# Will this change to a Trainium2 kernel pass its check?

The kernel runs 3 model parts in a row (nemotron, olmoe, olmo) on the 8 cores of one Trainium2 chip. It is written with Tile and Bass and kept as a source tree under src/, which a build step joins into one file. The check builds it, runs it in the instruction-level simulator with the race detector on, and compares the outputs with a reference. The source before the change passes.

## The change

~~~diff
--- a/src/nemotron/loads.py
+++ b/src/nemotron/loads.py
@@ -1,7 +1,7 @@
 from src.common.base import BF16, F32, N_CORES
 from src.common.stream import SHORT, Load, cut, rows_of
 from src.nemotron.config import D, FF_T, HEADS, KT, NEXT_D, NO, ROT, RUNS, SPAN, T, TH, TQ, XB, XC
-BETWEEN = 4
+BETWEEN = 6
 def by_partition(w):
     return w.rearrange("(b p c) f -> p b c f", b=XB, p=128)
 def load_inputs(L, make_identities, ones_under):
@@ -59,6 +59,6 @@
     beside = [up_proj(L, k, (0,), SHORT) for k in range(BETWEEN, RUNS)]
     behind_x2 = [up_proj(L, k, (1, 2), 2304) for k in range(RUNS)]
     loads = sum(beside + behind_x2 + [down_proj(L, g) for g in range(2)], [])
-    L.stream.load("n_second", loads[:-2], behind)
-    L.last_loads = loads[-2:]
+    L.stream.load("n_second", loads[:-1], behind)
+    L.last_load = loads[-1]
 
--- a/src/olmoe/loads.py
+++ b/src/olmoe/loads.py
@@ -32,7 +32,7 @@
 def load_first(L, last, behind):
     L.w = {}
     loads = qkv_loads(L)
-    L.stream.load("e_first", [*last, *loads[:1]], behind)
+    L.stream.load("e_first", [last, *loads[:1]], behind)
     L.ahead = loads[1:]
 def load_ahead(L, behind):
     L.stream.load("e_ahead", L.ahead + out_loads(L) + half_loads(L, 0, "w_gate"), behind)
--- a/src/schedule.py
+++ b/src/schedule.py
@@ -59,7 +59,7 @@
     e.x = e.sb.x.tile([NEXT_T, NEXT_D], BF16, "e_x")
     with n.xchg.block("sum", (*n_down.make_room(n), e.x), n_down.TRANSFERS, own_sends=True):
         n_down.send_next(n)
-        e_loads.load_first(e, n.last_loads, n.xchg.sent(n.parts))
+        e_loads.load_first(e, n.last_load, n.xchg.sent(n.parts))
         n_finish.own_centers(n, e.ownsel)
         n_finish.open_next(n)
         rest = n_down.Rest(n)
~~~

## Review

The diff changes BETWEEN from 4 to 6 and replaces last_loads by last_load, moving one load from e_first into n_second. This look asks where BETWEEN, last_load, the stream loads and the four block names n_second, n_first, e_first and e_ahead appear across src.

~~~text
$ grep -rnE 'BETWEEN|last_load|n_second|n_first|e_first|e_ahead|stream\.load|up_proj|down_proj|load_first|load_ahead' src
src/nemotron/start.py:7:from src.nemotron.loads import load_first, load_inputs
src/nemotron/start.py:18:    load_first(L)
src/nemotron/loads.py:4:BETWEEN = 4
src/nemotron/loads.py:43:def up_proj(L, k, tiles, piece=None):
src/nemotron/loads.py:48:def down_proj(L, g):
src/nemotron/loads.py:53:def load_first(L):
src/nemotron/loads.py:55:    L.stream.load("n_first", k_q_v(L) + norm2_gains(L) + out_proj(L))
src/nemotron/loads.py:57:    L.stream.load("n_between", sum([up_proj(L, k, (0,), SHORT) for k in range(BETWEEN)], []), behind)
src/nemotron/loads.py:59:    beside = [up_proj(L, k, (0,), SHORT) for k in range(BETWEEN, RUNS)]
src/nemotron/loads.py:60:    behind_x2 = [up_proj(L, k, (1, 2), 2304) for k in range(RUNS)]
src/nemotron/loads.py:61:    loads = sum(beside + behind_x2 + [down_proj(L, g) for g in range(2)], [])
src/nemotron/loads.py:62:    L.stream.load("n_second", loads[:-2], behind)
src/nemotron/loads.py:63:    L.last_loads = loads[-2:]
src/schedule.py:62:        e_loads.load_first(e, n.last_loads, n.xchg.sent(n.parts))
src/schedule.py:69:        e_loads.load_ahead(e, n.xchg.sent(e.x))
src/olmoe/rows.py:14:    L.stream.load("e_gate_1", half_loads(L, 1, "w_gate"))
src/olmoe/loads.py:32:def load_first(L, last, behind):
src/olmoe/loads.py:35:    L.stream.load("e_first", [*last, *loads[:1]], behind)
src/olmoe/loads.py:37:def load_ahead(L, behind):
src/olmoe/loads.py:38:    L.stream.load("e_ahead", L.ahead + out_loads(L) + half_loads(L, 0, "w_gate"), behind)
src/olmoe/loads.py:40:    L.stream.load("e_up_1", half_loads(L, 1, "w_up"))
src/olmoe/loads.py:43:    L.stream.load("e_down_ahead", down_loads(L, L.sb.w_down_ahead, range(AHEAD)))
src/olmoe/loads.py:45:    L.stream.load("e_down", down_loads(L, L.sb.w_down, range(AHEAD, XT)))
src/olmoe/loads.py:47:    L.stream.load("e_rest", half_loads(L, 0, "w_up"))
src/olmo/loads.py:26:    L.stream.load("o_early_keys", keys(L, L.sb.keys, 0, BEFORE_X))
src/olmo/loads.py:29:    L.stream.load("o_keys", loads + keys(L, L.sb.last_keys, NG - 2, NG), behind)
src/olmo/loads.py:31:    L.stream.load("o_values", cache_loads(L, L.sb.values, "v_past", range(NG)))
src/olmo/loads.py:45:    L.stream.load("o_gate_up", loads)
src/olmo/loads.py:65:    L.stream.load("o_down", every)
~~~

The grep put BETWEEN at src/nemotron/loads.py lines 4, 57 and 59, with its loads under block n_between, and last_loads at line 63 and src/schedule.py:62. This look asks what each load writes, into which tile, in which pieces, and what the behind argument is.

~~~text
$ cat -n src/nemotron/loads.py | sed -n '1,64p'
1	from src.common.base import BF16, F32, N_CORES
2	from src.common.stream import SHORT, Load, cut, rows_of
3	from src.nemotron.config import D, FF_T, HEADS, KT, NEXT_D, NO, ROT, RUNS, SPAN, T, TH, TQ, XB, XC
4	BETWEEN = 4
5	def by_partition(w):
6	    return w.rearrange("(b p c) f -> p b c f", b=XB, p=128)
7	def load_inputs(L, make_identities, ones_under):
8	    nc, ins, work = L.nc, L.ins, L.sb.work
9	    L.x = [L.sb.x.tile([TH + 1, 2, D // XB], BF16, f"x{b}") for b in range(XB)]
10	    L.b_row = work.tile([128, D // XB], BF16, "b_row")
11	    nc.vector.memset(L.b_row[:].bitcast(F32), 0.0)
12	    make_identities(L)
13	    ones = [ones_under(L, 0, nc.vector), ones_under(L, 1, nc.gpsimd)]
14	    x = ins["x"].rearrange("(a p) (b f) -> b p a f", p=TH, b=XB)
15	    L.g1 = work.tile([128, KT], BF16, "g1")
16	    g_a = ins["g_a"][:].rearrange("(b p c) -> p b c", b=XB, p=128)
17	    gain = Load(L.g1, g_a, L.g1[:].rearrange("p (b c) -> p b c", b=XB))
18	    first, second = (Load(L.x[b], x[b], L.x[b][0:TH]) for b in range(XB))
19	    L.stream.single(first, ones)
20	    L.stream.single(gain)
21	    L.stream.single(second, ones)
22	    L.trig = work.tile([2 * TQ, T // TQ, ROT], BF16, "trig")
23	    loads = [Load(L.b_row, ins["b_a"][:].rearrange("(b f) -> b f", b=XB), L.b_row[0:XB])]
24	    for i, name in enumerate(("cos", "sin")):
25	        loads.append(Load(L.trig, ins[name].rearrange("(q s) f -> q s f", q=TQ), L.trig[i * TQ : (i + 1) * TQ]))
26	    L.stream.small("n_vectors", loads)
27	def k_q_v(L):
28	    loads = []
29	    for name, n in (("w_k", XC), ("w_q", 4), ("w_v", XC)):
30	        for b in range(XB):
31	            some, slices = cut(L.sb.w_qkv, f"{name}{b}", by_partition(L.ins[name])[:, b], [n] * (XC // n))
32	            loads += some
33	            L.w.setdefault(name, []).extend(slices)
34	    return loads
35	def out_proj(L):
36	    wo = L.ins["w_o"].rearrange("(r h p) f -> h p r f", r=N_CORES, h=HEADS)
37	    loads, L.w["w_o"] = zip(*(cut(L.sb.w_o, f"wo{h}", wo[h], [N_CORES]) for h in range(HEADS)))
38	    return sum(loads, [])
39	def norm2_gains(L):
40	    L.gb2 = L.sb.work.tile([128, 2, SPAN], BF16, "gb2")
41	    src = lambda name: L.ins[name][:].rearrange("(p m) -> p m", m=SPAN)
42	    return [Load(L.gb2, src(name), L.gb2[:, i]) for i, name in enumerate(("g_m", "b_m"))]
43	def up_proj(L, k, tiles, piece=None):
44	    n, m = len(tiles), NO * k + tiles[0]
45	    loads, slices = cut(L.sb.w_up, f"wu{m}", rows_of(L.ins["w_up"], SPAN)[:, m : m + n], [n], piece)
46	    L.w["w_up"] |= {(tile, k): one for tile, one in zip(tiles, slices)}
47	    return loads
48	def down_proj(L, g):
49	    wd = L.ins["w_down"].rearrange("(i p) f -> p i f", p=128)
50	    columns, tiles = (slice(NEXT_D, D), [3, 3, 3]) if g else (slice(0, NEXT_D), [3, 3, 2, 1])
51	    loads, L.w["w_down", g] = cut(L.sb.w_down, f"wd{g}", wd[:, :, columns], tiles)
52	    return loads
53	def load_first(L):
54	    L.w = {"w_up": {}}
55	    L.stream.load("n_first", k_q_v(L) + norm2_gains(L) + out_proj(L))
56	def load_between(L, behind):
57	    L.stream.load("n_between", sum([up_proj(L, k, (0,), SHORT) for k in range(BETWEEN)], []), behind)
58	def load_second(L, behind):
59	    beside = [up_proj(L, k, (0,), SHORT) for k in range(BETWEEN, RUNS)]
60	    behind_x2 = [up_proj(L, k, (1, 2), 2304) for k in range(RUNS)]
61	    loads = sum(beside + behind_x2 + [down_proj(L, g) for g in range(2)], [])
62	    L.stream.load("n_second", loads[:-2], behind)
63	    L.last_loads = loads[-2:]
~~~

src/nemotron/loads.py lines 43-63 showed that BETWEEN moves up_proj tile 0 loads for k=4 and 5 to n_between, and that down_proj group 1 likely supplies the last loads. Following stream.load, SHORT and cut: how does the stream choose queues, pieces and semaphores, and what does behind order?

~~~text
$ cat -n src/common/stream.py | sed -n '1,80p'
1	from typing import Any, NamedTuple
2	from src.common.base import BF16, KIB
3	from src.common.order import hold, let_go
4	BESIDE = 2 * KIB
5	SHORT = 768
6	class Load(NamedTuple):
7	    tile: Any
8	    source: Any
9	    part: Any = None
10	    piece: int | None = None
11	    def start(self, queue):
12	        kw = {} if self.piece is None else {"max_dma_last_dim": self.piece}
13	        return queue.dma_start(out=self.tile[:] if self.part is None else self.part, in_=self.source, **kw)
14	def cut(area, name, source, sizes, piece=None):
15	    loads, slices, at = [], [], 0
16	    for n in sizes:
17	        tile = area.tile([source.shape[0], n, *source.shape[2:]], BF16, f"{name}_{at}")
18	        loads.append(Load(tile, source[:, at : at + n], piece=piece))
19	        slices += [tile[:, i] for i in range(n)]
20	        at += n
21	    return loads, slices
22	def rows_of(weight, k):
23	    return weight.rearrange("(p k) n -> p k n", k=k)
24	class Stream:
25	    LANES = 8
26	    def __init__(self, tc):
27	        self.tc, self.nc = tc, tc.nc
28	        self.lanes = [tc.alloc_semaphore(f"lane{k}") for k in range(self.LANES)]
29	        self.loads, self.last = 0, {}
30	    def load(self, name, loads, after=()):
31	        done, count = {}, {}
32	        with self.tc.tile_critical(name=f"load_{name}", done=done) as section:
33	            for load in loads:
34	                lane = self.lanes[self.loads % self.LANES]
35	                self.loads += 1
36	                if before := count.get(lane, 0):
37	                    self.nc.sync.wait_ge(lane, before)
38	                count[lane] = before + 16
39	                load.start(self.nc.sync).then_inc(lane, 16)
40	                done[lane, count[lane]] = [load.tile]
41	                self.last[lane] = load.tile
42	        for one in after:
43	            hold(self.tc, section, one, "DMA engines reserved for an exchange")
44	    def single(self, load, beside=()):
45	        inst = load.start(self.nc.sync)
46	        for one in beside:
47	            let_go(self.tc, inst, one, "they write other partitions")
48	    def small(self, name, loads):
49	        sem = self.tc.alloc_semaphore(f"small_{name}")
50	        tiles = list({id(load.tile): load.tile for load in loads}.values())
51	        with self.tc.tile_critical(name=f"small_{name}", done={(sem, 16 * len(loads)): tiles}):
52	            for load in loads:
53	                load.start(self.nc.scalar).then_inc(sem, 16)
54	    def landed(self):
55	        return list(self.last.values())
~~~

src/common/stream.py lines 25-43 showed eight lanes shared by the loads of all load() calls, counts restarting at zero in each section, and behind turned into hold. src/schedule.py:62 is the hunk: where do load_between, load_second and load_first stand against the exchanges, and what do they hold behind?

~~~text
$ cat -n src/schedule.py | sed -n '20,90p'
20	from src.olmo.plan import BANKS as O_BANKS
21	from src.olmo.project import project as o_project
22	from src.olmo.scores import all_scores, early_keys
23	from src.olmo.values import mix
24	from src.olmoe import attend as e_attend
25	from src.olmoe import finish as e_finish
26	from src.olmoe import loads as e_loads
27	from src.olmoe import prepare as e_prepare
28	from src.olmoe.down import down as e_down
29	from src.olmoe.experts import expand as e_expand
30	from src.olmoe.experts import gather as e_gather
31	from src.olmoe.overflow import overflow
32	from src.olmoe.plan import BANKS as E_BANKS
33	from src.olmoe.rows import TRANSFERS, make_room, rows, share
34	WARM_X2, WARM_X = 4, 18
35	def run(p):
36	    n = Layer(p, "nemotron", p.outs[0], N_BANKS, warm_cols=128)
37	    e = Layer(p, "olmoe", p.outs[1], E_BANKS)
38	    o = Layer(p, "olmo", p.outs[2], O_BANKS)
39	    rest = nemotron(p.arena.enter, n, e)
40	    olmoe(p.arena.enter, n, e, o, rest)
41	    olmo(p.arena.enter, n, e, o, p)
42	def nemotron(enter, n, e):
43	    enter("n.start")
44	    n_start(n)
45	    enter("n.attend")
46	    n_attend(n)
47	    enter("n.project")
48	    sent = n_project(n)
49	    enter("n.up")
50	    n_loads.load_second(n, [sent])
51	    n.c.fill_rest()
52	    e_prepare.load_small_inputs(e)
53	    e_prepare.make_constants(e)
54	    n_finish.make_selectors(n)
55	    n_expand(n)
56	    enter("n.down")
57	    e_prepare.finish_constants(e)
58	    n_finish.fill_selectors(n)
59	    e.x = e.sb.x.tile([NEXT_T, NEXT_D], BF16, "e_x")
60	    with n.xchg.block("sum", (*n_down.make_room(n), e.x), n_down.TRANSFERS, own_sends=True):
61	        n_down.send_next(n)
62	        e_loads.load_first(e, n.last_loads, n.xchg.sent(n.parts))
63	        n_finish.own_centers(n, e.ownsel)
64	        n_finish.open_next(n)
65	        rest = n_down.Rest(n)
66	        rest.add_below_next()
67	        enter("n.finish")
68	        n_finish.sum_next(n, e.x, e.rowsel)
69	        e_loads.load_ahead(e, n.xchg.sent(e.x))
70	    return rest
71	def olmoe(enter, n, e, o, rest):
72	    enter("e.attend")
73	    room = (*e_attend.make_room(e), *make_room(e), *n_down.make_rest_room(n))
74	    with e.xchg.block("rows", room, TRANSFERS + n_down.REST_TRANSFERS + 1, own_sends=True):
75	        rest.add_right()
76	        e_prepare.spread_input_gain(e)
77	        rest.add_below()
78	        e_attend.start(e)
79	        e_attend.attend(e, rest.send)
80	        n_finish.store_next(n, e.x)
81	        enter("e.rows")
82	        rows(e)
83	        enter("e.share")
84	        share(e)
85	        enter("e.late")
86	        e.xchg.settle("rows")
87	    enter("e.overflow")
88	    overflow(e)
89	    e_loads.load_rest_of_up(e)
90	    n_finish.sum_rest(n, e.rowsel)
~~~

src/schedule.py showed phases entered in turn, load_second after n_project in n.up and e load_first in n.down inside block sum; it did not show load_between. Tiles w_up and w_down from the hunk come from L.sb areas: where does the plan of the n layer place them, in which phases, and beside what?

~~~text
$ cat -n src/nemotron/plan.py | sed -n '1,60p'
1	from src.common.arena import LOW, MID, R1, R2, R3, SIDE, Span
2	from src.common.base import KIB
3	AREAS = {
4	    "w_up": Span(LOW, 54 * KIB, "n.start", "n.up"),
5	    "w_qkv": Span(SIDE, 30 * KIB, "n.start", "n.attend"),
6	    "w_o": Span(R3, 18 * KIB, "n.start", "n.project"),
7	    "w_down": Span(MID, 54 * KIB, "n.up", "n.down"),
8	    "x": Span(R2, 12 * KIB, "n.start", "n.attend"),
9	    "u": Span(LOW + 54 * KIB, 9984, "n.attend", "n.attend"),
10	    "work": Span(MID, 54 * KIB, "n.start", "n.project"),
11	    "mix_all": Span(MID + 54 * KIB, 9216, "n.attend", "n.project"),
12	    "x2_all": Span(LOW + 54 * KIB, 9216, "n.project", "n.up"),
13	    "norm2": Span(SIDE, 16 * KIB, "n.project", "n.up"),
14	    "tail": Span(SIDE + 24 * KIB, 8 * KIB, "n.project", "n.up"),
15	    "hid": Span(LOW + 56 * KIB, 3456, "n.hidden", "n.hidden"),
16	    "part": Span(MID + 54 * KIB, 9216, "n.down", "n.finish"),
17	    "recv": Span(R3, 4096, "n.down", "n.finish"),
18	    "recv_late": Span(R2 + 6144, 5120, "n.down", "e.overflow"),
19	    "x2_rows": Span(R2, 6144, "n.project", "e.overflow"),
20	    "x_rows": Span(LOW + 60 * KIB, 4096, "n.finish", "n.finish"),
21	    "late_rows": Span(R3 + 4096, 5120, "e.overflow", "e.finish"),
22	    "keep": Span(R1, 4096, "n.start", "e.overflow"),
23	}
24	BANKS = {
25	    "warm": 7, "warm_mix": 2, "warm_x2": 6,
26	    "c_row": 6, "xT": (0, 1, 2, 3, 4, 5, 6), "b_a": 7, "tabs": 3, "rstd": 3, "rep": (0, 4),
27	    "kk": 7, "z": (5, 6, 4), "zv": 2, "kr": 2, "vp": 3, "gt": (1, 7, 3, 3),
28	    "s": (1, 0, 7), "pT": (1, 0, 7), "o": (5, 6, 3), "cb": 4,
29	    "gb2": 3, "x2": (3, 4, 6), "sums": 5, "x2_rows": (7, 0), "tot": 7,
30	    "up": (0, 1, 2, 5, 6), "down": (3, 4, 7, 6, 0, 1, 6, 7, 5), "c_own": 2, "sum": (3, 4, 5, 2), "late_sum": (5, 6, 7),
31	}
~~~

src/nemotron/plan.py:4 and 7 placed w_up from n.start to n.up and w_down from n.up to n.down, so the earlier k=4 and k=5 loads stay in the same area. Where is load_between called, and what is RUNS set to?

~~~text
$ grep -rnE 'load_between|RUNS\b|^SPAN|SPAN, |def hold|hold\(|landed|def sent|TRANSFERS|LANES|lanes\b|\.last\b|let_go\(|def let_go|def settle|settle\(' src
src/nemotron/down.py:5:TRANSFERS = 2
src/nemotron/down.py:6:REST_TRANSFERS = 2
src/nemotron/config.py:21:SPAN, RUNS = 24, 8
src/nemotron/norm2.py:4:from src.nemotron.config import D, EPS, FF_T, NO, RUNS, T, TH
src/nemotron/norm2.py:8:    L.h2 = L.sb.norm2.tile([128, NO, RUNS, 208], BF16, "h2")
src/nemotron/norm2.py:9:    L.g2 = L.sb.keep.tile([128, NO, RUNS], F32, "g2")
src/nemotron/norm2.py:13:    for k, n in ((k, n) for k in range(RUNS) for n in tiles):
src/nemotron/project.py:6:from src.nemotron.loads import load_between
src/nemotron/project.py:30:    load_between(L, [keep_warm(L, 26)])
src/nemotron/gathered.py:3:from src.nemotron.config import RUNS, T
src/nemotron/gathered.py:16:        sizes = {"k": RUNS} if self.pattern == BY_SENDER else None
src/nemotron/up.py:4:from src.nemotron.config import FF_T, NO, RUNS, T
src/nemotron/up.py:20:    order = [(0, k) for k in range(RUNS)] + [(n, k) for k in range(RUNS) for n in range(1, NO)]
src/nemotron/finish.py:10:TRANSFERS = 1
src/nemotron/loads.py:3:from src.nemotron.config import D, FF_T, HEADS, KT, NEXT_D, NO, ROT, RUNS, SPAN, T, TH, TQ, XB, XC
src/nemotron/loads.py:56:def load_between(L, behind):
src/nemotron/loads.py:59:    beside = [up_proj(L, k, (0,), SHORT) for k in range(BETWEEN, RUNS)]
src/nemotron/loads.py:60:    behind_x2 = [up_proj(L, k, (1, 2), 2304) for k in range(RUNS)]
src/schedule.py:33:from src.olmoe.rows import TRANSFERS, make_room, rows, share
src/schedule.py:60:    with n.xchg.block("sum", (*n_down.make_room(n), e.x), n_down.TRANSFERS, own_sends=True):
src/schedule.py:74:    with e.xchg.block("rows", room, TRANSFERS + n_down.REST_TRANSFERS + 1, own_sends=True):
src/schedule.py:86:        e.xchg.settle("rows")
src/schedule.py:96:    with e.xchg.block("hidden", room, e_finish.TRANSFERS + n_finish.TRANSFERS + 1, own_sends=True):
src/schedule.py:117:        e.xchg.settle("hidden")
src/schedule.py:120:    with o.xchg.block("olmo", room, o_finish.TRANSFERS + 1, own_sends=True):
src/schedule.py:137:        p.settle(read=(o.row_b,), written=(o.ss_mine, o.z_mine, o.d_mine, o.v_new))
src/common/layer.py:14:    def settle(self, read=(), written=()):
src/common/layer.py:16:        landed = [*self.stream.landed(), *self.xchg.landed, *read]
src/common/layer.py:17:        sp.keepalive_nop([sp.lower_ap(t[:]) for t in landed])
src/common/arena.py:25:    def holds(self, stage):
src/common/arena.py:26:        return STAGES.index(self.first) <= STAGES.index(stage) <= STAGES.index(self.last)
src/common/stream.py:25:    LANES = 8
src/common/stream.py:28:        self.lanes = [tc.alloc_semaphore(f"lane{k}") for k in range(self.LANES)]
src/common/stream.py:29:        self.loads, self.last = 0, {}
src/common/stream.py:34:                lane = self.lanes[self.loads % self.LANES]
src/common/stream.py:41:                self.last[lane] = load.tile
src/common/stream.py:43:            hold(self.tc, section, one, "DMA engines reserved for an exchange")
src/common/stream.py:47:            let_go(self.tc, inst, one, "they write other partitions")
src/common/stream.py:54:    def landed(self):
src/common/stream.py:55:        return list(self.last.values())
(54 lines in all)
~~~

The grep found load_between at src/nemotron/project.py:30, held behind keep_warm(L, 26), and RUNS as 8 with SPAN 24 at src/nemotron/config.py:21. In project.py, what exchange, matmuls and queues surround that section, which two more loads of the same size now join?

~~~text
$ cat -n src/nemotron/project.py | sed -n '1,60p'
1	from src.common.base import ALU, BF16, F32, N_CORES
2	from src.common.pe import accumulate, copy_by, keep_warm, side_by_side
3	from src.common.token_rows import RUN, TR
4	from src.nemotron.config import D, HEADS, LATE, NO, T, TH, X2_ROWS, X2_STEP
5	from src.nemotron.gathered import BY_SENDER, Gathered
6	from src.nemotron.loads import load_between
7	from src.nemotron.norm2 import gains2
8	WARM_MIX = 22
9	def project(L):
10	    L.own.read()
11	    gains2(L)
12	    project_out(L)
13	    first, last = (Gathered(L.sb.x2_all, f"x2_all{k}", n, BY_SENDER) for k, n in enumerate((1, 2)))
14	    L.x2_all = [first.part(0), last.part(0), last.part(1)]
15	    L.part = L.sb.keep.tile([2 * N_CORES, 2, T], BF16, "part")
16	    L.x2_rows = L.sb.x2_rows.tile([X2_ROWS, D], BF16, "x2_rows")
17	    L.nc.gpsimd.memset(L.x2_rows[:].bitcast(F32), 0.0)
18	    with L.xchg.block("x2", (first.tile, last.tile, L.part, L.x2_rows), 5):
19	        x2c, done = send_x2(L, first, last)
20	        send_x2_rows(L, x2c)
21	    return done
22	def columns(ap, n):
23	    return ap[:, n::NO]
24	def project_out(L):
25	    nc = L.nc
26	    L.x2_ps = [L.ps("x2") for _ in range(NO)]
27	    for n, ps in enumerate(L.x2_ps):
28	        own = (columns(L.x_own[:, a], n) for a in range(2))
29	        side_by_side(nc, ps, TH, ((one, L.c.ident[:, 0:TH]) for one in own), stop=False)
30	    load_between(L, [keep_warm(L, 26)])
31	    for h, n in ((0, 0), (0, 1), (0, 2), (1, 0), (2, 0), (1, 1), (2, 1), (1, 2), (2, 2)):
32	        if (h, n) == (1, 0):
33	            keep_warm(L, WARM_MIX)
34	        pairs = ((columns(w, n), L.mix_all[h](r)) for r, w in enumerate(L.w["w_o"][h]))
35	        each = L.xchg.reader(L.mix_all[h].tile)
36	        accumulate(nc, L.x2_ps[n][:, 0:T], pairs, start=False, stop=h == HEADS - 1, each=each, skip_group_check=True)
37	def send_x2(L, first, last):
38	    nc, work = L.nc, L.sb.work
39	    tiles = [work.tile([128, n, T], BF16, f"x2c{k}") for k, n in enumerate((1, 2))]
40	    x2c = [tiles[0][:, 0], tiles[1][:, 0], tiles[1][:, 1]]
41	    sq = work.tile([128, NO, T], BF16, "x2sq")
42	    sums = L.ps("sums")
43	    for n, ps in enumerate(L.x2_ps):
44	        done = nc.vector.tensor_tensor(out=x2c[n], in0=ps[:, 0:T], in1=L.c_bc[:], op=ALU.add)
45	        if n != 1:
46	            (first, last)[n // 2].gather(L, tiles[n // 2])
47	    for n in range(NO):
48	        nc.vector.tensor_tensor(out=sq[:, n, :], in0=x2c[n], in1=x2c[n], op=ALU.mult)
49	        for i, src in enumerate((x2c[n], sq[:, n, :])):
50	            nc.tensor.matmul(
51	                sums[:, 0:T], lhsT=L.unit_cols[:, i, :], rhs=src, start=n + i == 0, stop=n == NO - 1,
52	                skip_group_check=True,
53	            )
54	    hilo = work.tile([2, 2, T], BF16, "hilo")
55	    nc.scalar.copy(out=hilo[:, 0, :], in_=sums[0:2, 0:T])
56	    nc.vector.tensor_tensor(out=hilo[:, 1, :], in0=sums[0:2, 0:T], in1=hilo[:, 0, :], op=ALU.subtract)
57	    L.xchg.gather(L.part[:], hilo[:], "R p a f -> S (R p) a f")
58	    return x2c, done
59	def send_x2_rows(L, x2c):
60	    for k, (tokens, rows) in enumerate(((slice(0, 128), slice(0, TR)), (slice(128, T), slice(TR, TR + LATE)))):
~~~

src/nemotron/project.py:30-36 showed n_between held behind keep_warm and followed by the w_o matmuls that read mix_all through the exchange. Open hazards: lane counts across sections (src/common/stream.py:31-41), w_down over work bytes, a cycle through hold, and matmul waits. What does Tile's tile_critical do with done and with semaphores used again?

~~~text
$ grep -rnE 'tile_critical|done=|critical.*sem|sem.*critical' docs
(library or docs, not printed)
~~~

The grep pointed to docs/trainium-docs/programming-models/02-tile.md lines 118-160, where line 147 says values count from section entry so that sections may share a semaphore. Does a section wait, before its first increment, for increments and tiles of earlier sections, and does sharing a lane order one section behind another?

~~~text
$ cat -n docs/trainium-docs/programming-models/02-tile.md | sed -n '116,168p'
(library or docs, not printed)
~~~

Lines 147-157 answered for sections with done=: counts start at section entry, an increment on a listed semaphore waits for the previous section's count on it, and body accesses wait for earlier work on their tensors. Open from src/nemotron/plan.py:7 and 10: w_down replaces work, whose x2c tiles an exchange sends. How are sends, own_sends and hold tracked?

~~~text
$ grep -rnE 'own_sends|local_sem|def sent|def hold|def let_go|add_manual_dep|DependencyClass|tile_pool|release|synchronizes|tile_critical|def block|def gather|def enter|def tile\(|alloc_sbuf' src/common
src/common/token_rows.py:16:def gather_rows(L, out, rows):
src/common/arena.py:25:    def holds(self, stage):
src/common/arena.py:33:    def tile(self, shape, dtype, name, at=None):
src/common/arena.py:68:    def enter(self, stage):
src/common/arena.py:75:    with tc.tile_pool(name="sbuf", bufs=1) as sbuf, tc.psum_pool(name="psum", bufs=1) as psum:
src/common/stream.py:32:        with self.tc.tile_critical(name=f"load_{name}", done=done) as section:
src/common/stream.py:51:        with self.tc.tile_critical(name=f"small_{name}", done={(sem, 16 * len(loads)): tiles}):
src/common/order.py:3:def hold(tc, inst, one, reason):
src/common/order.py:4:    sync = mybir.DependencyInfo(mybir.DependencyClass.Sync, mybir.DependencyReason.DATA)
src/common/order.py:5:    tc.add_manual_dep(inst, one.ins.name, sync, reason=reason)
src/common/order.py:6:def let_go(tc, inst, one, reason):
src/common/order.py:15:        return self.tc.tile_critical(name=name, done=done)
src/common/collect.py:18:                    place(rank), src, remote_sem=sem, local_sem=own, pid=pid, routing_id=rid,
src/common/exchange.py:23:    def block(self, name, outs, transfers, own_sends=False):
src/common/exchange.py:25:            replica_groups=GROUPS, sems=transfers + own_sends, shared_outs=[whole(t) for t in outs], stream=name
src/common/exchange.py:28:            self.own, self.sources = self.slots.pop() if own_sends else None, []
src/common/exchange.py:29:            if own_sends:
src/common/exchange.py:41:        sem, how = self.slot(), {"local_sem": self.own} if own and self.own else {}
src/common/exchange.py:44:            self.sources.append((src, self.nc.gpsimd.remote_dma_broadcast_local_sem_inc))
src/common/exchange.py:47:    def gather(self, dst, src, pattern=SLOTS, sizes=None):
src/common/exchange.py:60:    def sent(self, tile):
~~~

src/common/order.py:3-5 showed that hold adds a Sync dependency; src/common/exchange.py:23-60 holds block, own, sources, gather and sent. Open: the sender's read of work tiles under w_down, and what sent(n.parts) gives e_first. How does block count sends, and which instruction or wait does sent return?

~~~text
$ cat -n src/common/exchange.py | sed -n '1,80p'
1	from contextlib import contextmanager
2	from src.common.base import GROUPS, N_CORES
3	from src.common.collect import PointToPoint
4	from src.common.order import let_go
5	SLOTS = "R p f -> S p R f"
6	STACK = "R a f -> S (R a) f"
7	SLICES = "R p S f -> S p R f"
8	COLUMNS = "R p (S f) -> S p R f"
9	TOKEN_ROWS = "R (S a) f -> S (R a) f"
10	DEAL_ROWS = "R (w S z) f -> S (w R z) f"
11	DEALT = "R (w z) f -> S (w R z) f"
12	def whole(tile):
13	    return tile[(slice(None),) * len(tile.shape)]
14	class Exchange(PointToPoint):
15	    def __init__(self, tc):
16	        self.tc, self.nc = tc, tc.nc
17	        self.cc, self.slots = None, []
18	        self.sends = {}
19	        self.landed = []
20	        self.own, self.sources = None, []
21	        self.unsettled = {}
22	    @contextmanager
23	    def block(self, name, outs, transfers, own_sends=False):
24	        with self.tc.collective(
25	            replica_groups=GROUPS, sems=transfers + own_sends, shared_outs=[whole(t) for t in outs], stream=name
26	        ) as self.cc:
27	            self.slots, self.landed = list(self.cc.sems), list(outs)
28	            self.own, self.sources = self.slots.pop() if own_sends else None, []
29	            if own_sends:
30	                self.unsettled[name] = self.cc, self.own, self.sources
31	            yield self
32	        assert not self.slots, f"{name}: {len(self.slots)} semaphores too many"
33	        self.cc = None
34	    def settle(self, name):
35	        cc, own, sources = self.unsettled.pop(name)
36	        total = sum(count for _, count in sources)
37	        cc.wait_inc(own, total, acquire_for_writing=[src for src, _ in sources], block_collective=True)
38	    def slot(self):
39	        return self.slots.pop(0)
40	    def _broadcast(self, dst, src, own=True, **pattern):
41	        sem, how = self.slot(), {"local_sem": self.own} if own and self.own else {}
42	        total = self.cc.remote_dma_broadcast_einops(dst, src, remote_sem=sem, **pattern, **how)
43	        if how:
44	            self.sources.append((src, self.nc.gpsimd.remote_dma_broadcast_local_sem_inc))
45	        self.sends.setdefault(dst.tensor.name, []).append(self.cc.last_trigger)
46	        return self.cc.wait_inc(sem, total, acquire=[dst])
47	    def gather(self, dst, src, pattern=SLOTS, sizes=None):
48	        return self._broadcast(dst, src, repeat=pattern, sizes=sizes)
49	    def scatter(self, dst, src, pattern=SLICES, sizes=None, own=True):
50	        return self._broadcast(dst, src, own, rearrange=pattern, sizes=sizes)
51	    def hand_on(self, x, rows, src):
52	        columns = x[rows].rearrange("t (g r f) -> t g r f", g=src.shape[1], r=N_CORES)
53	        return self.gather(columns, src, "R p g f -> S p g R f")
54	    def received(self, inst, tile):
55	        for send in self.sent(tile):
56	            let_go(self.tc, inst, send, "the receive semaphore covers the send to oneself")
57	        return inst
58	    def reader(self, tile):
59	        return lambda inst: self.received(inst, tile)
60	    def sent(self, tile):
61	        return self.sends[tile[:].tensor.name]
~~~

src/common/exchange.py:42-46 passes local_sem just for own_sends blocks; x2 in src/nemotron/project.py:18 has none, and sent returns the triggers at line 45. Open: may the w_down tile moved into n_second overwrite a work tile with later reads? How does src/common/arena.py:33 and 68 place tiles and refuse stale ones?

~~~text
$ cat -n src/common/arena.py | sed -n '1,80p'
1	from collections import Counter
2	from contextlib import contextmanager
3	from itertools import combinations
4	from types import SimpleNamespace
5	from typing import NamedTuple
6	from src.common.base import BF16, F32, KIB, bytes_of
7	from src.common.stages import STAGES
8	SBUF_BYTES = 212832
9	BANK_BYTES = 2 * KIB
10	LOW = 0
11	MID = 64 * KIB
12	SIDE = 128 * KIB
13	R0 = 160 * KIB
14	R1 = R0 + 2560
15	R2 = R1 + 4096
16	R3 = R2 + 12288
17	R4 = R3 + 9216
18	R5 = R4 + 9216
19	R6 = R5 + 5632
20	class Span(NamedTuple):
21	    at: int
22	    size: int
23	    first: str
24	    last: str
25	    def holds(self, stage):
26	        return STAGES.index(self.first) <= STAGES.index(stage) <= STAGES.index(self.last)
27	    def meets(self, other):
28	        bytes_meet = self.at < other.at + other.size and other.at < self.at + self.size
29	        return bytes_meet and (self.holds(other.first) or other.holds(self.first))
30	class Area:
31	    def __init__(self, arena, name, span):
32	        self.arena, self.name, self.span, self.next = arena, name, span, 0
33	    def tile(self, shape, dtype, name, at=None):
34	        start = self.next if at is None else at
35	        end = start + bytes_of(shape, dtype)
36	        self.next = max(self.next, end)
37	        assert end <= self.span.size, f"{self.name}: {name} ends {end - self.span.size} bytes too late"
38	        assert self.span.holds(self.arena.now), f"{self.name} is not there in {self.arena.now}"
39	        return self.arena.sbuf.tile(shape, dtype, name=name, offset=self.span.at + start)
40	    def slots(self, n, shape, dtype, name):
41	        for turn in range(1 << 30):
42	            yield self.tile(shape, dtype, name, at=turn % n * bytes_of(shape, dtype))
43	class Banks:
44	    def __init__(self, arena, plan):
45	        self.arena, self.plan, self.turns = arena, plan, Counter()
46	        for name in plan:
47	            assert isinstance(plan[name], int) or self._ring(name), f"{name} has no banks"
48	    def _ring(self, name):
49	        while isinstance(self.plan[name], str):
50	            name = self.plan[name]
51	        return name
52	    def __call__(self, name, shape=None, dtype=F32):
53	        ring = self._ring(name)
54	        bank = self.plan[ring]
55	        if not isinstance(bank, int):
56	            bank = bank[self.turns[ring] % len(bank)]
57	            self.turns[ring] += 1
58	        shape = shape or [128, BANK_BYTES // (2 if dtype == BF16 else 4)]
59	        return self.arena.psum.tile(shape, dtype, name=f"ps_{name}", offset=BANK_BYTES * bank)
60	class Arena:
61	    def __init__(self, sbuf, psum, plans):
62	        self.sbuf, self.psum, self.plans, self.now = sbuf, psum, plans, STAGES[0]
63	        spans = {f"{layer}.{name}": span for layer, plan in plans.items() for name, span in plan.items()}
64	        for name, span in spans.items():
65	            assert span.at % 32 == 0 and span.at + span.size <= SBUF_BYTES, f"{name} is outside SBUF"
66	        for (a, one), (b, other) in combinations(spans.items(), 2):
67	            assert not one.meets(other), f"{a} and {b} share bytes in one stage"
68	    def enter(self, stage):
69	        assert STAGES.index(stage) >= STAGES.index(self.now), f"{stage} comes before {self.now}"
70	        self.now = stage
71	    def areas(self, layer):
72	        return SimpleNamespace(**{k: Area(self, f"{layer}.{k}", span) for k, span in self.plans[layer].items()})
73	@contextmanager
74	def open_arena(tc, plans):
75	    with tc.tile_pool(name="sbuf", bufs=1) as sbuf, tc.psum_pool(name="psum", bufs=1) as psum:
76	        yield Arena(sbuf, psum, plans)
~~~

src/common/arena.py:27-29 and 66-67 refuse areas that share bytes in one stage, and line 39 hands bytes to the pool by offset; those lines did not show which work tiles have late readers, so that stays open. Does the changed kernel build, run without a race and match the reference?

## Verdict

1. Change: BETWEEN 6 moves the k=4 and k=5 tile-0 loads from n_second to n_between; one w_down load moves from e_first to n_second (src/nemotron/loads.py:56-63). Load order is unchanged, so Stream.loads % 8 gives each load its old lane (stream.py:34).
2. Memory: cut calls area.tile in the same order (loads.py:43-52), so offsets stay. w_up is owned from n.start and w_down from n.up (plan.py:4, 7); both sections run in those stages, and arena.py:66-67 refuses areas that share bytes in one stage.
3. Lanes: counts restart per section (stream.py:31-41). Tile's page says, for semaphores listed in done=, that an increment waits for the previous section's count and that the count at entry is added to the body's own wait_ge. Loads of two sections on one lane therefore stay apart, and done lists each tile.
4. Queue: n_between is held behind keep_warm (project.py:30), n_second behind the value of n_project (schedule.py:48-50), e_first behind sent(n.parts) (schedule.py:62). The moved w_down load loses that last hold, whose stated reason is reserved DMA engines (stream.py:43); that likely costs time only.
5. Weightiest risk looked at: the moved w_down load writes earlier in the span of work, but at bytes 43,008 to 49,152 of it, where by the sizes work has no tile. In a section with done=, Tile makes a body access wait for earlier work on its tensors. Late readers of work and the end of the x2 sends were not read; the moved tile shares no byte with a work tile, so a late reader is unlikely.
6. Likely outcome: it passes.

Forecast: passes.

## The check

~~~text
tile_stack_nemotron_olmoe_olmo_b.py: 51 modules, 2838 lines
Relative error of output 0 in the simulator: 6.171e-03
Relative error of output 1 in the simulator: 7.137e-03
Relative error of output 2 in the simulator: 8.804e-03
1 passed
~~~

## What the pass rests on

The check passed with errors up to 8.804e-03, so the work-reader risk did not fire. src/common/stream.py:36-37 gives two loads of n_second on one lane their order, and the moved w_down load is one such. When does the race detector call increments of two DMAs on one semaphore a SemaphoreRace?

~~~text
$ grep -rnE 'SemaphoreRace|semaphore race' docs
(nothing)
~~~

The lane order within a section at src/common/stream.py:36-37 is the candidate guard. Do the library sources state what the detector raises when a wait can be met by increments of two DMAs that nothing orders?

~~~text
$ grep -rnE 'SemaphoreRace|semaphore race' lib/concourse
(library or docs, not printed)
~~~

The docs search found nothing; the library search pointed to lib/concourse/race_detector.pyi:42, where SemaphoreRace is declared as a kind of RaceCondition, and did not say when it fires. Do the lines around that one describe unordered increments on one semaphore?

~~~text
$ cat -n lib/concourse/race_detector.pyi | sed -n '1,80p'
(library or docs, not printed)
~~~

lib/concourse/race_detector.pyi:41-42 showed SemaphoreRace as a subclass of RaceCondition and did not say when it fires. The choice falls on the lane wait at src/common/stream.py:36-37, within n_second, which now holds 16 loads on eight lanes. Does the check report a SemaphoreRace when that section alone lacks the wait?

The wait at src/common/stream.py:37 keeps two loads of one section from being in flight on one lane. n_second now has 2 + 8 + 7 - 1 = 16 loads on eight lanes: two run numbers at BETWEEN 6, RUNS 8, four plus three w_down tiles less one. The moved w_down load is the sixteenth and shares its lane with the eighth. Without the wait, increments of both loads can meet the count 16 that done gives for the first tile, so its reader can start early. The race detector should report SemaphoreRace.

~~~diff
--- a/src/common/stream.py
+++ b/src/common/stream.py
@@ -33,7 +33,7 @@
             for load in loads:
                 lane = self.lanes[self.loads % self.LANES]
                 self.loads += 1
-                if before := count.get(lane, 0):
+                if (before := count.get(lane, 0)) and name != "n_second":
                     self.nc.sync.wait_ge(lane, before)
                 count[lane] = before + 16
                 load.start(self.nc.sync).then_inc(lane, 16)
~~~

The build likely succeeds, and the simulator stops with SemaphoreRace on a lane semaphore, at the second load that increments it in n_second or at a matmul's wait for the first.

~~~text
tile_stack_nemotron_olmoe_olmo_b.py: 51 modules, 2838 lines
E   concourse.bass_interp.WorkerRaceCondition: Worker process crashed during simulation: 1 (exit code 1), 2 (exit code 1), 3 (exit code 1), 4 (exit code 1), 5 (exit code 1), 6 (exit code 1), 7 (exit code 1), 8 (exit code 1)
E   Worker 1 raised bass_rust.SemaphoreRace: PE (I-7175) waits for semaphore $106 lane5 >= 48, which can be met by SP (I-1161) (incremented it to 48) and also by SP (I-1169) (incremented it to 64): on hardware the wait may pass after either.
E   (The other workers' errors are in this exception's `raised`, and on stderr.)
1 failed
~~~

## Why

The change shifts section boundaries but keeps the order of loads: BETWEEN in src/nemotron/loads.py sends two up_proj loads to n_between, and one w_down load joins n_second, now 16 loads on eight lanes. Within a section, src/common/stream.py:36-37 makes SP wait for a lane's earlier count before that lane's next load. With that wait skipped in n_second alone, the run raised SemaphoreRace: PE's wait for lane5 >= 48 could be met by SP's increment to 48 or to 64. The message names no tile, and the runs isolate neither the order between sections nor that between the moved w_down load and earlier users of the work area's bytes. In these runs, n_second passed where each reuse of a lane waited for the earlier count, and failed where that wait was skipped.

Read before the verdict: src/nemotron/loads.py:1-64, src/common/stream.py:1-80, src/schedule.py:20-90, src/nemotron/plan.py:1-60, src/nemotron/project.py:1-60, docs/trainium-docs/programming-models/02-tile.md:116-168, src/common/exchange.py:1-80, src/common/arena.py:1-80.
